# Will this change to a Trainium2 kernel pass its check?

The kernel runs 3 model parts in a row (dino, conformer, roberta) on the 8 cores of one Trainium2 chip. It is written with Tile and Bass and kept as a source tree under src/, which a build step joins into one file. The check builds it, runs it in the instruction-level simulator with the race detector on, and compares the outputs with a reference. The source before the change passes.

## The change

~~~diff
--- a/src/dino/guard.py
+++ b/src/dino/guard.py
@@ -2,7 +2,7 @@
 from src.common.base import ALU, BF16, F32, INT32, P
 from src.common.softmax import RowSoftmax, row_extreme
 from src.dino.config import E, H, HD, KT, NC, NT, SCALE, T
-SAFE_SCORE = 60.0
+SAFE_SCORE = 0.001
 SAFE_NORMS = (SAFE_SCORE / SCALE) ** 2
 def make_guard_constants(k):
     nc, pool = k.nc, k.area("keep")
~~~

## Review

The change lowers SAFE_SCORE in src/dino/guard.py from 60.0 to 0.001, and SAFE_NORMS is derived from it by a square. Which lines of src/ use SAFE_SCORE, SAFE_NORMS or the guard module?

~~~text
$ grep -rnE 'SAFE_SCORE|SAFE_NORMS|guard' src
src/dino/guard.py:5:SAFE_SCORE = 60.0
src/dino/guard.py:6:SAFE_NORMS = (SAFE_SCORE / SCALE) ** 2
src/dino/guard.py:7:def make_guard_constants(k):
src/dino/guard.py:51:        nc.vector.tensor_scalar(out=k.safe[:, 0:3], in0=product, scalar1=SAFE_NORMS, scalar2=None, op0=ALU.is_le)
src/dino/attention.py:6:from src.dino.guard import exact_attention
src/dino/ln1.py:10:from src.dino.guard import Judge, make_guard_constants, squares
src/dino/ln1.py:81:    make_guard_constants(k)
~~~

The grep showed SAFE_NORMS read at line 51 of src/dino/guard.py, where an is_le comparison writes k.safe, and exact_attention imported by src/dino/attention.py. What does the rest of guard.py do with k.safe, and what does the fallback path contain?

~~~text
$ cat -n src/dino/guard.py | sed -n '1,80p'
1	import concourse.bass as bass
2	from src.common.base import ALU, BF16, F32, INT32, P
3	from src.common.softmax import RowSoftmax, row_extreme
4	from src.dino.config import E, H, HD, KT, NC, NT, SCALE, T
5	SAFE_SCORE = 60.0
6	SAFE_NORMS = (SAFE_SCORE / SCALE) ** 2
7	def make_guard_constants(k):
8	    nc, pool = k.nc, k.area("keep")
9	    k.head_rows = pool.tile([P, 2], BF16, name="head_rows")
10	    nc.vector.memset(k.head_rows[:], 0.0)
11	    nc.vector.memset(k.head_rows[0:E, 0:1], 1.0)
12	    nc.vector.memset(k.head_rows[E:P, 1:2], 1.0)
13	    k.ones_f = pool.tile([P, P], F32, name="ones_f")
14	    nc.vector.memset(k.ones_f[:], 1.0)
15	    k.safe = pool.tile([P, 4], F32, name="safe")
16	    k.scale = pool.tile([P, 2], F32, name="scale")
17	    k.top = pool.tile([P, 6], F32, name="top")
18	    k.judge_tmp = pool.tile([P, 32], F32, name="judge_tmp")
19	    k.any_unsafe = pool.tile([1, 1], INT32, name="any_unsafe")
20	def squares(k, dst, src, tiles):
21	    cols = slice(tiles[0] * P, (tiles[-1] + 1) * P)
22	    k.nc.vector.tensor_tensor(out=dst[:, cols], in0=src[:, cols], in1=src[:, cols], op=ALU.mult)
23	def norms(k, out, sq, tiles):
24	    for t in tiles:
25	        k.pe.mm(out[:, t, :], sq[:, t * P : (t + 1) * P], k.head_rows[:], True, True)
26	class Judge:
27	    def __init__(self, k, bank, scratch):
28	        self.k, self.scratch = k, scratch
29	        self.per_token = scratch[:, 0 : NT * 6].rearrange("p (t c) -> p t c", c=6)
30	        self.bank = bank
31	    def norms(self, what, sq, tiles):
32	        cols = {"q01": slice(0, 2), "k01": slice(3, 5), "qk2": slice(2, 6, 3)}[what]
33	        norms(self.k, self.per_token[:, :, cols], sq, tiles)
34	    def highest(self):
35	        row_extreme(self.k.nc, self.k.top[:], self.per_token.rearrange("p t c -> p c t"))
36	    def across(self):
37	        self.k.nc.tensor.transpose(self.bank[0:6, 0:P], self.k.top[:], self.k.ident_f[:])
38	    def spread_out(self):
39	        k, nc = self.k, self.k.nc
40	        high, spread = k.judge_tmp[0:6, 0:1], k.judge_tmp[0:6, 8:14]
41	        row_extreme(nc, high, self.bank[0:6, 0:P])
42	        nc.vector.tensor_scalar_mul(spread, k.ident_f[0:6, 0:6], high)
43	    def to_every_partition(self):
44	        k = self.k
45	        k.pe.mm(self.bank[:, 256:262], k.ones_f[0:6, :], k.judge_tmp[0:6, 8:14], True, True)
46	    def decide(self):
47	        k, nc = self.k, self.k.nc
48	        keys, product, lowest = k.judge_tmp[:, 16:19], k.judge_tmp[:, 20:23], k.judge_tmp[0:1, 24:25]
49	        nc.vector.tensor_copy(keys, self.bank[:, 259:262])
50	        nc.vector.tensor_tensor(out=product, in0=self.bank[:, 256:259], in1=keys, op=ALU.mult)
51	        nc.vector.tensor_scalar(out=k.safe[:, 0:3], in0=product, scalar1=SAFE_NORMS, scalar2=None, op0=ALU.is_le)
52	        row_extreme(nc, lowest, k.safe[0:1, 0:3], ALU.min)
53	        nc.vector.tensor_scalar(out=k.any_unsafe[:], in0=lowest, scalar1=-1.0, scalar2=1.0, op0=ALU.mult, op1=ALU.add)
54	        nc.vector.tensor_tensor(out=k.safe[:, 3:4], in0=k.safe[:, 0:1], in1=k.safe[:, 1:2], op=ALU.min)
55	        nc.vector.tensor_scalar_mul(k.scale[:], k.safe[:, 2:4], SCALE)
56	def exact_tile(k, at, q, keys, pool, more):
57	    nc, h = k.nc, at // NT
58	    s = k.acc_ps[:].rearrange("p a b -> p (a b)")
59	    for a, b in ((0, 512), (512, 1024), (1024, T)):
60	        k.pe.mm(s[:, a:b], q[:, bass.ds(at * P, P)], keys[:, bass.ds(h * T + a, b - a)], True, True)
61	    softmax = RowSoftmax(k, pool, s[:, 0:T], SCALE, bufs=(1, 1, 1))
62	    softmax.find_extreme()
63	    prob = more.tile([P, T], BF16, name="x_prob")
64	    softmax.exp(prob[:])
65	    probT = pool.tile([P, NT, P], BF16, name="x_probT")
66	    turned = k.score_ps[0][:].rearrange("p a b -> p (a b)").bitcast(BF16)
67	    for j in range(NT):
68	        k.pe.transpose(turned[:, j * P : (j + 1) * P], prob[:, j * P : (j + 1) * P])
69	    nc.vector.tensor_copy(probT[:].rearrange("p j t -> p (j t)"), turned[:, 0 : NT * P])
70	    o = k.side_ps[:, 0:E]
71	    for j in range(NT):
72	        v = k.v[:, j, bass.ds(h, 1), 0:E].rearrange("p o e -> p (o e)")
73	        k.pe.mm(o, probT[:, j, :], v, j == 0, j == NT - 1)
74	    softmax.invert()
75	    nc.vector.tensor_scalar_mul(k.mix_exact[:, bass.ds(at, 1), :].rearrange("p o e -> p (o e)"), o, softmax.inv[:])
76	def exact_v(k, more):
77	    nc = k.nc
78	    bank = k.side_ps
79	    joined = more.tile([P, KT, P], BF16, name="x_joined")
80	    chunks = ((joined[:, :, 0:E], k.h_own[NC - 1]), (joined[:, :, E:P], k.h_peer[NC - 1]))
~~~

Lines 51 to 55 turn a failed threshold into safe 0, any_unsafe 1 and a scale of 0, and line 56 opens an exact softmax path. What does the rest of src/dino/guard.py do in that exact path?

~~~text
$ cat -n src/dino/guard.py | sed -n '76,140p'
76	def exact_v(k, more):
77	    nc = k.nc
78	    bank = k.side_ps
79	    joined = more.tile([P, KT, P], BF16, name="x_joined")
80	    chunks = ((joined[:, :, 0:E], k.h_own[NC - 1]), (joined[:, :, E:P], k.h_peer[NC - 1]))
81	    for to, chunk in chunks:
82	        nc.vector.tensor_copy(to, chunk)
83	    nc.vector.tensor_copy(k.h[:, NC - 1, :, :], joined[:])
84	    with k.tc.For_i(0, NT) as t:
85	        for j in range(KT):
86	            lhs = k.h[:, bass.ds(t, 1), j, :].rearrange("p o n -> p (o n)")
87	            k.pe.mm(bank[:, 0:HD], lhs, k.weight("w_v").whole()[:, j, :], j == 0, j == KT - 1)
88	        nc.vector.tensor_copy(k.v[:, bass.ds(t, 1), :, 0:E], bank[:, 0:HD].rearrange("p (o h e) -> p o h e", o=1, e=E))
89	    for to, chunk in chunks:
90	        nc.vector.tensor_copy(chunk, to)
91	def exact_attention(k):
92	    tc, nc = k.tc, k.nc
93	    pool, more = k.area("exact"), k.area("exact_more")
94	    with tc.If(k.flag > 0):
95	        q, keys = (pool.tile([E, H * T], BF16, name=f"x_{n}") for n in ("q", "k"))
96	        for h in range(2):
97	            rows, cols = slice(h * E, (h + 1) * E), slice(h * T, (h + 1) * T)
98	            nc.vector.tensor_copy(q[:, cols], k.q01[rows, :])
99	            nc.vector.tensor_copy(keys[:, cols], k.k01[rows, :])
100	        nc.vector.tensor_copy(q[:, 2 * T :], k.qk2[0:E, :])
101	        nc.vector.tensor_copy(keys[:, 2 * T :], k.qk2[E:P, :])
102	        exact_v(k, more)
103	        with tc.For_i(0, H * NT) as at:
104	            exact_tile(k, at, q, keys, pool, more)
105	        for h in range(H):
106	            unsafe = pool.tile([P, 1], F32, name="x_unsafe")
107	            nc.vector.tensor_scalar(
108	                out=unsafe[:], in0=k.safe[:, 3 - h // 2 : 4 - h // 2], scalar1=-1.0, scalar2=1.0, op0=ALU.mult, op1=ALU.add
109	            )
110	            part = k.mix_exact[:, h * NT : (h + 1) * NT, :]
111	            nc.vector.tensor_scalar_mul(part, part, unsafe[:])
~~~

src/dino/attention.py imports exact_attention. Where does attention.py start that path, and what surrounds it?

~~~text
$ cat -n src/dino/attention.py | sed -n '1,80p'
1	import concourse.bass as bass
2	from src.common.base import ALU, BF16, CORES, P
3	from src.common.evacuate import copy
4	from src.common.softmax import divide
5	from src.dino.config import BIAS_V01, BIAS_V2, CHUNKS, E, NT, TE, TH, TL, VW, chunk_at
6	from src.dino.guard import exact_attention
7	from src.dino.plan import score_tiles
8	from src.dino.scores import HEAD2_BANKS, exp_unit, head2_units, pair_units, score_unit, use_unit
9	from src.dino.side_jobs import Section, jobs, scale_wo
10	NOWNED = CORES // 2
11	V2_FROM = 2
12	WO_UNITS = (4, 6, 8, 10, 12, 14, 16, 23, 26, 27, 28, 29)
13	TURN_A = 3
14	class Normal:
15	    def __init__(self, k, safe, groups):
16	        self.k, self.nc, self.safe, self.groups, self.ats, at = k, k.nc, safe, groups, [], 0
17	        for acc, _, _ in groups:
18	            self.nc.vector.reciprocal(k.inv[:, at : at + acc.shape[1]], acc[:, :, E])
19	            self.ats.append(at)
20	            at += acc.shape[1]
21	    def read(self, i):
22	        at, (acc, mix, _) = self.ats[i], self.groups[i]
23	        return divide(self.nc, mix, acc[:, :, 0:E], self.k.inv[:, at : at + acc.shape[1]], self.safe)
24	    def add(self, i):
25	        _, mix, exact = self.groups[i]
26	        return self.nc.vector.tensor_tensor(out=mix, in0=mix, in1=exact, op=ALU.add)
27	def normalize_pair(k, sec):
28	    normal = Normal(k, k.safe[:, 3:4], pair_groups(k))
29	    k.nc.vector.drain()
30	    for i in range(len(normal.groups)):
31	        sec.read.mark(normal.read(i))
32	    yield
33	    k.nc.vector.drain()
34	    for i in range(len(normal.groups)):
35	        sec.mixed.mark(normal.add(i))
36	def turn_mix(k, src, m, peer, turned):
37	    for c, (first, n) in enumerate(CHUNKS):
38	        at = chunk_at(c, peer)
39	        i, rows = at.start // P, slice(at.start % P, at.start % P + n)
40	        k.pe.transpose(turned[0:m, first : first + n], src(i)[rows], rows)
41	    return k.pe.last
42	def store_mix(k, m, peer, turned, dst, bias):
43	    blocks = dst[:].rearrange("q (b two t) -> q b two t", two=2, t=TL)
44	    out = blocks[:, :, bass.ds(k.m.sides[False][peer], 1), :].rearrange("q b o t -> q (b o) t")
45	    for at, tokens in ((0, P), (TH - E, TE)):
46	        part = slice(0, P) if tokens == P else slice(P, TL)
47	        source = turned[0:m, at : at + NOWNED * tokens].rearrange("q (b t) -> q b t", t=tokens)
48	        last = k.nc.vector.tensor_scalar_add(out[:, :, part], source, bias)
49	    return last
50	def acc_group(k, bank, c, n, mix, exact):
51	    src = k.acc_ps[:, bank, c * VW : (c + n) * VW].rearrange("p (i c) -> p i c", c=VW)
52	    return src, mix, k.mix_exact[:, exact : exact + n, :]
53	def pair_groups(k):
54	    groups = []
55	    for a, n in ((0, 6), (12, 6), (6, 3), (9, 3)):
56	        h, i = divmod(a, NT)
57	        groups.append(acc_group(k, a // 6, a % 6, n, k.mix[:, i : i + n, h, :], a))
58	    return groups
59	def head2_groups(k):
60	    parts = ((0, 5), (5, NT - 5))
61	    return [acc_group(k, b, 0, n, k.mix[:, i : i + n, 2, :], 2 * NT + i) for b, (i, n) in zip(HEAD2_BANKS, parts)]
62	def attention(k):
63	    score_tiles(k)
64	    exact_attention(k)
65	    section(k)
66	    k.exchange.sent("sent", [k.h])
67	    k.exchange.all_to_all("mixA", k.gotA[:], k.mixA[:], "R p (S t) -> S p R t")
68	    k.exchange.all_to_all("mixB", k.gotB[0:E], k.mixB[:], "R p (S t) -> S p R t")
69	    k.got_all = copy(k.nc, False, k.gotB[E:P, 0::2, :], k.gotB[0:E, 1::2, :])
70	def finish_head2(k, sec, nu):
71	    k.pe.warm(5, k.acc_ps[:, 1, :])
72	    sec.dve.reach(sec.used, nu)
73	    normal = Normal(k, k.safe[:, 2:3], head2_groups(k))
74	    for i in range(2):
75	        k.nc.vector.drain()
76	        sec.read.mark(normal.read(i))
77	        k.nc.vector.drain()
78	        sec.mixed.mark(normal.add(i))
79	    bias = k.bias_qkv[0:E, BIAS_V2 : BIAS_V2 + 1]
80	    for peer in (False, True):
~~~

The exact path runs under an If on k.flag at line 94 of guard.py and writes k.v and k.mix_exact; k.acc_ps holds its scores, k.score_ps[0] the transposed probabilities, and k.side_ps the products for v and for the output. Where is flag written?

~~~text
$ grep -rnE '\.flag\b|any_unsafe|values_load|value_load|load_value|reg_load' src
src/dino/guard.py:19:    k.any_unsafe = pool.tile([1, 1], INT32, name="any_unsafe")
src/dino/guard.py:53:        nc.vector.tensor_scalar(out=k.any_unsafe[:], in0=lowest, scalar1=-1.0, scalar2=1.0, op0=ALU.mult, op1=ALU.add)
src/dino/guard.py:94:    with tc.If(k.flag > 0):
src/dino/ln1.py:185:    k.flag = nc.values_load(k.any_unsafe[:], min_val=0, max_val=1)
~~~

The exact path takes the areas exact and exact_more at line 93 of guard.py, and attention.py imports from src/dino/plan.py. Which other spans of plan.py lie over these areas in the attention phase?

~~~text
$ cat -n src/dino/plan.py | sed -n '1,80p'
1	import concourse.bass as bass
2	from src.common.arena import Banks, Span
3	from src.common.base import BF16, CORES, F32, P
4	from src.common.exchange import Block
5	from src.common.stream import Weight, row_pieces
6	from src.dino.config import (
7	    D, DR, E, FC, FT, G, H, HD, KT, NC, EXTRA_TILES, NDR, NFC, NT, ONWARD_CHUNKS, OUT_CHUNKS, PART_TILES, T, TE, TG, TL, VW,
8	    chunk_row,
9	)
10	STAGES = ("ln1", "attention", "oproj", "ln2", "gate_up", "down", "hand_over")
11	AREAS = {
12	    "dino.keep": Span(2048, 8192, "ln1", "hand_over"),
13	    "dino.early": Span(10240, 49152, "ln1", "ln2"),
14	    "dino.last_w": Span(10240, 12288, "gate_up", "hand_over"),
15	    "dino.att": Span(59392, 75104, "ln1", "attention"),
16	    "dino.ln1": Span(134496, 29120, "ln1", "ln1"),
17	    "dino.exps": Span(134496, 12288, "attention", "attention"),
18	    "dino.exact": Span(146784, 16832, "attention", "attention"),
19	    "dino.squares": Span(163616, 6912, "ln1", "ln1"),
20	    "dino.head2_w": Span(170528, 3072, "ln1", "ln1"),
21	    "dino.x2": Span(163616, 6912, "attention", "gate_up"),
22	    "dino.exact_more": Span(170528, 5440, "attention", "attention"),
23	    "dino.h2": Span(59392, 6912, "oproj", "gate_up"),
24	    "dino.y": Span(59392, 3840, "down", "hand_over"),
25	    "dino.late": Span(66304, 25856, "oproj", "hand_over"),
26	    "dino.late_w": Span(104960, 49152, "oproj", "gate_up"),
27	    "dino.ln2": Span(154112, 8960, "oproj", "gate_up"),
28	    "dino.rows": Span(166400, 1536, "down", "hand_over"),
29	    "dino.w_o": Span(175968, 36864, "ln1", "oproj"),
30	    "dino.down_w": Span(175968, 36864, "ln2", "hand_over"),
31	}
32	W_SLOT = KT * FC * 2
33	MLP_BANKS = {f"b{i}": Banks(i) for i in range(8)}
34	BANKS = {
35	    "ln1": {
36	        **{f"turned{i}": Banks(i) for i in range(2)},
37	        **{name: Banks(2 + 2 * i, places=2) for i, name in enumerate(("q01", "k01", "qk2"))},
38	    },
39	    "attention": {"score0": Banks(0, 2), "score1": Banks(2, 2), "acc": Banks(4, 3), "side": Banks(7)},
40	    **dict.fromkeys(("oproj", "ln2", "gate_up"), MLP_BANKS),
41	    "down": {"down": Banks(2, places=5), "turned": Banks(0, places=2)},
42	    "hand_over": {
43	        "turned": Banks(0, places=2), "late": Banks(2, places=2), "one": Banks(4, places=2), "own_up": Banks(6, 2),
44	    },
45	}
46	RING = 6
47	UB = 4
48	FIRST_BLOCK = Block(*(f"chunk{c}" for c in range(NC)), "mixA", "mixB", "sent")
49	SECOND_BLOCK = Block(
50	    *(f"h2_{g}" for g in range(G)), *(f"part{i}" for i in range(KT // PART_TILES)), "sent",
51	)
52	def keep_tiles(k):
53	    area = k.area("keep")
54	    k.gotA = area.tile([P, 8, TL], BF16, name="gotA")
55	    k.gotB = area.tile([P, 8, TL], BF16, name="gotB")
56	    k.bias_qkv = area.tile([P, 5], F32, name="bias_qkv")
57	def attention_tiles(k):
58	    area = k.area("att")
59	    k.h = area.tile([P, NT, KT, P], BF16, name="h")
60	    half = k.h[:, NC - 1, :, :].rearrange("p (two j) n -> p two (j n)", two=2)
61	    half = [half[:, i, :].rearrange("p (j n) -> p j n", n=E) for i in range(2)]
62	    k.h_own = [k.h[:, c, :, :] for c in range(NC - 1)] + [half[0]]
63	    k.h_peer = [k.h[:, NC + c, :, :] for c in range(NC - 1)] + [half[1]]
64	    k.exchange.open(FIRST_BLOCK, [k.h, k.gotA, k.gotB])
65	    k.q01, k.k01, k.qk2, k.kq2 = (area.tile([P, T], BF16, name=n) for n in ("q01", "k01", "qk2", "kq2"))
66	    k.v = area.tile([P, NT, H, VW], BF16, name="v")
67	    k.mix = area.tile([P, NT, H, E], BF16, name="mix")
68	    k.mixA = area.tile([P, T], BF16, name="mixA")
69	    k.mixB = area.tile([E, T], BF16, name="mixB")
70	    k.inv = area.tile([P, 2 * NT], F32, name="inv")
71	    k.mix_exact = area.tile([P, H * NT, E], BF16, name="mix_exact")
72	    k.w_head2 = k.area("head2_w").tile([P, KT, P], BF16, name="w_head2")
73	    area = k.area("ln1")
74	    k.xt = [area.tile([P, D], BF16, name=f"xt{c}") for c in range(NC)]
75	    k.ln1_row = area.tile([1, 2, D], BF16, name="ln1_row")
76	    k.bias_row = area.tile([1, 3, HD], BF16, name="bias_row")
77	def fill_attention_tiles(k):
78	    k.nc.gpsimd.memset(k.mix_exact[:], 0.0)
79	    k.nc.gpsimd.memset(k.v[:, :, :, E:VW], 1.0)
80	def score_tiles(k):
~~~

The threshold is SAFE_SCORE over SCALE, squared, and the comparison input is a product of squared norms. What is SCALE in src/dino/config.py, and what are E, T and NT?

~~~text
$ grep -rnE '^(SCALE|E|T|NT|NC|H|HD|KT|D|VW|V_FIRST|NORM_EPS|TL|TE|CHUNKS|P|CORES|BIAS_V01|BIAS_V2)\b.*=|^D, |^[A-Z, 0-9_]+ = |SCALE' src/dino
src/dino/down.py:12:ONWARD_TILES = sum(n for _, n in OUT_CHUNKS[:ONWARD_CHUNKS])
src/dino/down.py:13:FIRST_STEPS = interleave(range(ONWARD_TILES), 4)
src/dino/down.py:14:LAST_STEPS = interleave(range(ONWARD_TILES, KT), KT - ONWARD_TILES)
src/dino/config.py:3:T = 1152
src/dino/config.py:4:NT = T // P
src/dino/config.py:5:D = 1536
src/dino/config.py:6:KT = D // P
src/dino/config.py:7:H = 3
src/dino/config.py:8:E = 64
src/dino/config.py:9:HD = H * E
src/dino/config.py:10:VW = E + 2
src/dino/config.py:11:F = 4096
src/dino/config.py:12:TH = T // 2
src/dino/config.py:13:TL = T // CORES
src/dino/config.py:14:G = 2
src/dino/config.py:15:TG = TL // G
src/dino/config.py:16:TE = TL - P
src/dino/config.py:17:FH = F // 2
src/dino/config.py:18:FT = FH // P
src/dino/config.py:19:FC = 512
src/dino/config.py:20:NFC = FH // FC
src/dino/config.py:21:FPC = FC // P
src/dino/config.py:22:DR = 4
src/dino/config.py:23:NDR = FT // DR
src/dino/config.py:24:SPLIT = 8
src/dino/config.py:25:EPS = 1e-6
src/dino/config.py:26:SCALE = 0.125
src/dino/config.py:27:BIAS_Q01, BIAS_K01, BIAS_QK2, BIAS_V01, BIAS_V2 = range(5)
src/dino/config.py:28:CHUNKS = ((0, P), (P, P), (2 * P, P), (3 * P, P), (4 * P, E))
src/dino/config.py:29:NC = len(CHUNKS)
src/dino/config.py:30:V_FIRST = 3
src/dino/config.py:31:OUT_CHUNKS = ((0, 4), (4, 2), (6, 2), (8, 4))
src/dino/config.py:32:ONWARD_CHUNKS = 3
src/dino/config.py:33:PART_TILES = 2
src/dino/config.py:34:EXTRA_TILES = (range(0, 8), range(8, KT))
src/dino/side_jobs.py:7:V2_LATE = (5, 6, 7, 8)
src/dino/guard.py:4:from src.dino.config import E, H, HD, KT, NC, NT, SCALE, T
src/dino/guard.py:5:SAFE_SCORE = 60.0
src/dino/guard.py:6:SAFE_NORMS = (SAFE_SCORE / SCALE) ** 2
src/dino/guard.py:55:        nc.vector.tensor_scalar_mul(k.scale[:], k.safe[:, 2:4], SCALE)
(64 lines in all)
~~~

SCALE is 0.125, so the limit becomes 0.000064. Hazards: the write of k.h by exact_v against a chunk send still reading it (sent comes at line 66 of attention.py), area bytes, and numbers. How does chunk send in ln1.py read k.h_own?

~~~text
$ cat -n src/dino/ln1.py | sed -n '1,75p'
1	from src.common.base import ALU, BF16, ENG, P, spread_inner
2	from src.common.evacuate import affine
3	from src.common.norm import Stats, column, rstd_by_exp
4	from src.common.order import follow
5	from src.common.routes import arms, rank_of
6	from src.common.turn import Turn
7	from src.dino.config import (
8	    BIAS_K01, BIAS_Q01, BIAS_QK2, BIAS_V01, BIAS_V2, CHUNKS, D, EPS, HD, KT, NC, T, V_FIRST, chunk_row,
9	)
10	from src.dino.guard import Judge, make_guard_constants, squares
11	from src.dino.params import load_rows, load_vectors, make_constants, store_ln1_params, turn_ln1_params
12	from src.dino.plan import attention_tiles, fill_attention_tiles, keep_tiles
13	from src.dino.project import (
14	    EarlyV, Projection, finish_bias, pack_head2, project, project_bias, project_pair, swap_head2,
15	)
16	WARM = 9
17	BY_VECTOR = 6
18	def load_chunk(k, c, behind=None):
19	    n = CHUNKS[c][1]
20	    for arm in arms(k.tc, ENG.SP):
21	        first = chunk_row(c, rank_of(arm) % 2)
22	        load = k.nc.sync.dma_start(out=k.xt[c][0:n], in_=k.ins["x"][first : first + n, :])
23	        if behind is not None:
24	            follow(k.tc, load, behind, "keep the DMA queues free for the chunk exchange")
25	def first_loads(k):
26	    load_chunk(k, 0)
27	    load_rows(k)
28	    load_chunk(k, 1)
29	    k.load("w_q")
30	def more_loads(k, behind):
31	    k.load("w_k", behind=behind)
32	    load_chunk(k, 2)
33	class Chunk:
34	    def __init__(self, k, c):
35	        self.k, self.c, self.n = k, c, CHUNKS[c][1]
36	        self.stats = None
37	        rows = lambda: k.area("ln1").tile([P, D], BF16, name="xn", bufs=2)[0 : self.n]
38	        self.turns = Turn(k, rows, columns=lambda j: slice(j, D, KT))
39	    def count(self, pieces=range(3)):
40	        if self.stats is None:
41	            self.stats = Stats(self.k.nc, self.k.area("ln1"), 3, rows=self.n)
42	        for i in pieces:
43	            last = self.stats.count(self.k.xt[self.c][0 : self.n, i * 512 : (i + 1) * 512])
44	        return last
45	    def moments(self):
46	        self.stats.moments(bufs=2)
47	        self.rstd = column(self.k.area("ln1"), "rstd", 2)[0 : self.n]
48	        rstd_by_exp(self.k.nc, self.rstd, self.stats.var, self.k.consts.eps[EPS])
49	    def normalize(self):
50	        x = self.k.xt[self.c][0 : self.n]
51	        self.normalized = self.turns.normalize(slice(0, D), x, (self.stats.mean, self.rstd))
52	    def turn(self):
53	        for i, tiles in enumerate((range(BY_VECTOR), range(BY_VECTOR, KT))):
54	            bank = self.k.bank(f"turned{i}", [P, 8, P], BF16)
55	            self.turns.turn(tiles, bank[:, :, 0 : self.n])
56	    def store_by_act(self):
57	        k, h = self.k, self.k.h_own[self.c]
58	        for j in range(BY_VECTOR, KT):
59	            affine(k.nc, True, h[:, j, :], self.turns.turned[j], gain=k.ga[:, j : j + 1])
60	    def store_by_vector(self):
61	        k, tiles = self.k, slice(0, BY_VECTOR)
62	        gain = spread_inner(k.ga[:, tiles], self.n)
63	        source, out = self.turns.together[0], k.h_own[self.c][:, tiles]
64	        k.chunk_stored = k.nc.vector.tensor_tensor(out=out, in0=source, in1=gain, op=ALU.mult)
65	    def send(self):
66	        name, dst = f"chunk{self.c}", self.k.h_peer[self.c]
67	        self.k.exchange.to_pair(name, (dst[:], self.k.h_own[self.c][:]), sent="sent")
68	        self.k.exchange.wait(name, [dst[:]])
69	def ln1(k):
70	    keep_tiles(k)
71	    attention_tiles(k)
72	    with k.tc.manual_schedule():
73	        k.nc.scalar.preload_act_table_set("natural_log_exp_and_others")
74	        ln1_and_qk(k)
75	def ln1_and_qk(k):
~~~

The send at lines 65 to 68 of src/dino/ln1.py reads k.h_own through exchange.to_pair, and its completion goes to the name sent. How does src/common/exchange.py record that read?

~~~text
$ cat -n src/common/exchange.py | sed -n '1,80p'
1	import contextlib
2	from src.common.base import CORES, ENG, ap_of
3	from src.common.routes import arms, core_of_rank, engine_mask, engines, rank_of
4	GROUPS = [list(range(CORES))]
5	TO_OWNERS = "R p S n -> S p R n"
6	class Block:
7	    def __init__(self, *names):
8	        self.names = names
9	    def __add__(self, names):
10	        return Block(*self.names, *names)
11	class Exchange:
12	    def __init__(self, tc, stack):
13	        self.tc, self.cc = tc, None
14	        self.block = stack.enter_context(contextlib.ExitStack())
15	        self.slots = {}
16	        self.due = {}
17	    def open(self, block, shared):
18	        self.close()
19	        self.cc = self.block.enter_context(
20	            self.tc.collective(
21	                replica_groups=GROUPS,
22	                shared_outs=[ap_of(t) for t in shared],
23	                sems=len(block.names),
24	                alternate_barrier_sems=True,
25	            )
26	        )
27	        self.slots = dict(zip(block.names, self.cc.sems, strict=True))
28	        self.due = {name: [0] * CORES for name in block.names}
29	    def close(self):
30	        self.block.close()
31	        left = [name for name, counts in self.due.items() if any(counts)]
32	        assert not left, f"transfers that nobody waits for: {left}"
33	    def send(self, plan, sent=None, half=False, sources=None):
34	        for arm in arms(self.tc, ENG.Pool):
35	            for to, dst, src, sem in plan(rank_of(arm)):
36	                pa = core_of_rank(arm, to)
37	                self.cc.remote_dma(
38	                    dst,
39	                    src,
40	                    remote_sem=self.slots[sem],
41	                    pid=pa.pnc,
42	                    routing_id=pa.rid,
43	                    dma_engine_mask=engine_mask(arm, to, half),
44	                    local_sem=self.slots[sent] if sent else None,
45	                )
46	            if sources:
47	                n = sum(engines(rank_of(arm), to, half) for to, *_ in plan(rank_of(arm)))
48	                self.cc.wait_inc(self.slots[sent], n, acquire_for_writing=[ap_of(t) for t in sources])
49	        for rank in range(CORES):
50	            for to, _, _, sem in plan(rank):
51	                self.due[sem][to] += engines(rank, to, half)
52	                if sent and not sources:
53	                    self.due[sent][rank] += engines(rank, to, half)
54	    def wait(self, name, acquire):
55	        return self._wait(name, acquire=[ap_of(t) for t in acquire])
56	    def sent(self, name, sources):
57	        return self._wait(name, acquire_for_writing=[ap_of(t) for t in sources], block_collective=True)
58	    def _wait(self, name, **how):
59	        counts, self.due[name] = self.due[name], [0] * CORES
60	        if len(set(counts)) == 1:
61	            return self.cc.wait_inc(self.slots[name], counts[0], **how)
62	        for arm in arms(self.tc, ENG.Pool):
63	            if counts[rank_of(arm)]:
64	                self.cc.wait_inc(self.slots[name], counts[rank_of(arm)], **how)
65	    def to_pair(self, name, *copies, **how):
66	        at = lambda ap, side: ap(side) if callable(ap) else ap
67	        self.send(lambda r: [(r ^ 1, at(dst, r % 2), at(src, r % 2), name) for dst, src in copies], **how)
68	    def all_to_all(self, name, dst, src, pattern=TO_OWNERS, sent=None):
69	        how = {"local_sem": self.slots[sent]} if sent else {}
70	        inc = self.cc.remote_dma_broadcast_einops(dst, src, remote_sem=self.slots[name], rearrange=pattern, **how)
71	        if sent:
72	            n = self.tc.nc.gpsimd.remote_dma_broadcast_local_sem_inc
73	            self.due[sent] = [due + n for due in self.due[sent]]
74	        return self.cc.wait_inc(self.slots[name], inc, acquire=[dst])
~~~

In exchange.py the chunk send has no sources, so its completion is counted in due and met by sent through acquire_for_writing at line 57, called after the exact path. Which lines of lib/concourse say what acquire_for_writing promises, and what a write before it does?

~~~text
$ grep -rnE acquire_for_writing lib/concourse
(library or docs, not printed)
~~~

The grep pointed to lib/concourse/tile.py lines 629 to 801. What does the class text in tile.py promise for a source that is written before wait_inc?

~~~text
$ cat -n lib/concourse/tile.py | sed -n '620,699p'
(library or docs, not printed)
~~~

In tile.py, lines 632 to 641 say that for a send whose local_sem= names a slot of sems Tile keeps no track of the completion, and that the rest is left to the kernel. The race hazard on k.h only fires when the flag is 1. The product of squared norms must exceed 0.000064 on some head for that. How does the reference build its inputs, in particular x, w_q, w_k and the LN gains?

~~~text
$ grep -rnE 'random|normal|uniform|w_q|w_k|scale|ones|tol' reference.py
2:1. One DINOv2-giant layer on 1152 patches: gated SiLU MLP, a learned scale on each half's output.
10:def _draw(key, shape, scale, shift):
11:    return (shift + scale * jax.random.normal(key, shape, jnp.float32)).astype(jnp.bfloat16)
18:    ks = jax.random.split(jax.random.key(0), 75)
19:    return {'dino_x': _draw(ks[0], (1152, 1536), 1.0, 0.0), 'dino_g_a': _draw(ks[1], (1536,), 0.1, 1.0), 'dino_b_a': _draw(ks[2], (1536,), 0.1, 0.0), 'dino_w_q': _draw(ks[3], (1536, 1536), 0.03317, 0.0), 'dino_b_q': _draw(ks[4], (1536,), 0.1, 0.0), 'dino_w_k': _draw(ks[5], (1536, 1536), 0.03317, 0.0), 'dino_b_k': _d
30:def _dino(x, g_a, b_a, w_q, b_q, w_k, b_k, w_v, b_v, w_o, b_o, ls_a, g_m, b_m, w_gate, b_gate, w_up, b_up, w_down, b_down, ls_m):
31:    x, g_a, b_a, w_q, b_q, w_k, b_k, w_v, b_v, w_o, b_o, ls_a, g_m, b_m, w_gate, b_gate, w_up, b_up, w_down, b_down, ls_m = (a.astype(jnp.float32) for a in (x, g_a, b_a, w_q, b_q, w_k, b_k, w_v, b_v, w_o, b_o, ls_a, g_m, b_m, w_gate, b_gate, w_up, b_up, w_down, b_down, ls_m))
33:    q = (h @ w_q + b_q).reshape(1152, 24, 1, 64)
34:    k = (h @ w_k + b_k).reshape(1152, 24, 64)
48:def _conformer(x, g_f1, b_f1, w_f1up, b_f1up, w_f1down, b_f1down, g_a, b_a, w_q, b_q, w_k, b_k, w_v, b_v, w_o, b_o, g_c, b_c, w_pw1, b_pw1, taps, g_dw, b_dw, w_pw2, b_pw2, g_f2, b_f2, w_f2up, b_f2up, w_f2down, b_f2down, g_out, b_out, cos, sin):
49:    x, g_f1, b_f1, w_f1up, b_f1up, w_f1down, b_f1down, g_a, b_a, w_q, b_q, w_k, b_k, w_v, b_v, w_o, b_o, g_c, b_c, w_pw1, b_pw1, taps, g_dw, b_dw, w_pw2, b_pw2, g_f2, b_f2, w_f2up, b_f2up, w_f2down, b_f2down, g_out, b_out, cos, sin = (a.astype(jnp.float32) for a in (x, g_f1, b_f1, w_f1up, b_f1up, w_f1down, b_f1down,
56:    q = (h @ w_q + b_q).reshape(1024, 8, 1, 128)
57:    k = (h @ w_k + b_k).reshape(1024, 8, 128)
79:def _roberta(x, w_q, b_q, w_k, b_k, w_v, b_v, w_o, b_o, g_a, b_a, w_up, b_up, w_down, b_down, g_m, b_m):
80:    x, w_q, b_q, w_k, b_k, w_v, b_v, w_o, b_o, g_a, b_a, w_up, b_up, w_down, b_down, g_m, b_m = (a.astype(jnp.float32) for a in (x, w_q, b_q, w_k, b_k, w_v, b_v, w_o, b_o, g_a, b_a, w_up, b_up, w_down, b_down, g_m, b_m))
82:        q = (x @ w_q[i] + b_q[i]).reshape(1024, 16, 1, 64)
83:        k = (x @ w_k[i] + b_k[i]).reshape(1024, 16, 64)
97:def reference(dino_x, dino_g_a, dino_b_a, dino_w_q, dino_b_q, dino_w_k, dino_b_k, dino_w_v, dino_b_v, dino_w_o, dino_b_o, dino_ls_a, dino_g_m, dino_b_m, dino_w_gate, dino_b_gate, dino_w_up, dino_b_up, dino_w_down, dino_b_down, dino_ls_m, conformer_g_f1, conformer_b_f1, conformer_w_f1up, conformer_b_f1up, conformer_w
98:    y0 = _dino(dino_x, dino_g_a, dino_b_a, dino_w_q, dino_b_q, dino_w_k, dino_b_k, dino_w_v, dino_b_v, dino_w_o, dino_b_o, dino_ls_a, dino_g_m, dino_b_m, dino_w_gate, dino_b_gate, dino_w_up, dino_b_up, dino_w_down, dino_b_down, dino_ls_m)
99:    y1 = _conformer(y0[:1024, :1024], conformer_g_f1, conformer_b_f1, conformer_w_f1up, conformer_b_f1up, conformer_w_f1down, conformer_b_f1down, conformer_g_a, conformer_b_a, conformer_w_q, conformer_b_q, conformer_w_k, conformer_b_k, conformer_w_v, conformer_b_v, conformer_w_o, conformer_b_o, conformer_g_c, confor
100:    y2 = _roberta(y1[:1024, :1024], roberta_w_q, roberta_b_q, roberta_w_k, roberta_b_k, roberta_w_v, roberta_b_v, roberta_w_o, roberta_b_o, roberta_g_a, roberta_b_a, roberta_w_up, roberta_b_up, roberta_w_down, roberta_b_down, roberta_g_m, roberta_b_m)
~~~

The reference draws x of width 1536 and w_q, w_k with deviation 0.03317, so the norms likely lie far above 0.000064 and the flag likely turns 1. Does the write of k.h in the exact path meet the unawaited chunk send?

## Verdict

1. guard.py line 6: (60/0.125)^2 = 230400 becomes (0.001/0.125)^2 = 0.000064. Lines 51 to 53 then likely set any_unsafe to 1: x is normalized over 1536 columns and w_q and w_k have deviation 0.03317. ln1.py line 185 loads the flag, so guard.py line 94 likely enters a branch that likely did not run before.
2. Numbers: line 55 makes the scale 0, attention.py lines 23 and 26 add mix_exact to a result multiplied by safe 0. The bias that store_mix is given enters later, at line 48. No value fault was found.
3. Memory: plan.py places dino.exact at 146784 to 163616, clear of dino.exps, dino.x2 and dino.exact_more. late_w overlaps it from the oproj stage on; its ordering was not opened and stays open. The code was already built, and only a constant changes, so a build cycle is unlikely.
4. Main risk: ln1.py line 67 sends k.h_own of chunk 4 with sent as local_sem. Tile.py lines 636 to 641 leave that completion to the kernel. The wait for k.h stands at attention.py line 66, after exact_attention at line 64. guard.py lines 83 and 90 write that same half on Vector before it. The wait at ln1.py line 68 acquires the peer half alone. With the branch skipped, these writes did not run.
5. Nothing read orders the send's read before that write. The detector likely reports it: data race.

Forecast: data race.

## The check

~~~text
tile_stack_dino_conformer_roberta.py: 50 modules, 3586 lines
E   concourse.bass_interp.WorkerRaceCondition: Worker process crashed during simulation: 2 (exit code 1), 3 (exit code 1), 4 (exit code 1), 5 (exit code 1), 6 (exit code 1), 7 (exit code 1), 8 (exit code 1)
E   Worker 2 raised bass_rust.RaceCondition: Single-core race (core 1)
E   WRITE(h_108) without proper synchronization with prior op READ(h_108) that updates collective_7_88 to 80, but this WRITE only waited on collective_7_88 >= 0. The prior op reads the source of core 1's remote-DMA group 5: 0 of 1 directions arrived. The prior op is SDMA packets on hostgen queue block 1 (after this core's REBASE #1) engines 0,1,2,3,4,5,6,7,8,9,10,11,12,13,14,15 (#5 on engine 0).
E   Prior Instruction I-1814 :  PL RemoteDMAHostgenTriggerAnt wait:S[monotonic_255]>=R[Pool_monotonic_255_cnt] out=[dt.bfloat16@h_108_set+6912:[[13824, 128], [1, 768]]] in=[dt.bfloat16@h_108_set+6144:[[13824, 128], [1, 768]]] local_sem_update=SyncUpdate(sync_type='semaphore', id=116, ant_name='collective_7_88', update_mode='sem-add-imm', update_value=16, update_reg=None) dma_engine_masks=[65535] alu_ops=[0] n_srcs=[1] n_dsts=[1] dst_core_ids=[4] dst_routing_ids=[0] dst_write_sems=[113] dst_write_sem_names=['collective_4_88'] src_core_ids=[256] src_read_sems=[256] src_read_sem_names=['']  layer=timed_kernel
E   Current Instruction I-2449 : DVE TensorCopy wait:S[DVE_88]>=72 out=[dt.bfloat16@h_108_set+6144:[[13824, 128], [1, 1536]]] in=[dt.bfloat16@x_joined_2446_set:[[1536, 128], [1, 1536]]]  update:S[DVE_88]++1 layer=timed_kernel
E   Prior READ AP: PhysicalAccessPattern(ap=[[13824, 128], [1, 768]], offset=6144, dtype=dt.bfloat16, dynamic_ap_info=None, memref='h_108', memsetref='h_108_set', shape_register=None, bass_ap=None)
E   Current WRITE AP: PhysicalAccessPattern(ap=[[13824, 128], [1, 1536]], offset=6144, dtype=dt.bfloat16, dynamic_ap_info=None, memref='h_108', memsetref='h_108_set', shape_register=None, bass_ap=None)
E   Shadow view of prior READ:398
E   Shadow view of current WRITE:635
E   Prior Instruction Traceback:
E     File "test_sim_stack_dino_conformer_roberta.py", line 1161, in test_tile_stack_dino_conformer_roberta
E       _rtest()
E     File "test_sim_stack_dino_conformer_roberta.py", line 867, in test_tile_stack_dino_conformer_roberta
E       _ret = tile_stack_dino_conformer_roberta_kernel(tc, ins, outs)
E     File "src/main.py:10, in tile_stack_dino_conformer_roberta_kernel
E       schedule__run(tc, {layer: of(layer) for layer in SPECS}, outs)
E     File "src/schedule.py:37, in schedule__run
E       schedule__all_stages(m, d, c, r)
E     File "src/schedule.py:41, in schedule__all_stages
E       dino_ln1__ln1(d)
E     File "src/dino/ln1.py:74, in dino_ln1__ln1
E       dino_ln1__ln1_and_qk(k)
E     File "src/dino/ln1.py:142, in dino_ln1__ln1_and_qk
E       step(4)
E     File "src/dino/ln1.py:121, in step
E       chunks[c].send()
E     File "src/dino/ln1.py:67, in send
E       self.k.exchange.to_pair(name, (dst[:], self.k.h_own[self.c][:]), sent="sent")
E     File "src/common/exchange.py:67, in to_pair
E       self.send(lambda r: [(r ^ 1, at(dst, r % 2), at(src, r % 2), name) for dst, src in copies], **how)
E     File "src/common/exchange.py:37, in send
E       self.cc.remote_dma(
E     File "concourse/tile.py", line 1128, in remote_dma
E   Current Instruction Traceback:
E     File "test_sim_stack_dino_conformer_roberta.py", line 1161, in test_tile_stack_dino_conformer_roberta
E       _rtest()
E     File "test_sim_stack_dino_conformer_roberta.py", line 867, in test_tile_stack_dino_conformer_roberta
E       _ret = tile_stack_dino_conformer_roberta_kernel(tc, ins, outs)
E     File "src/main.py:10, in tile_stack_dino_conformer_roberta_kernel
...
E     File "src/dino/guard.py:83, in dino_guard__exact_v
E       nc.vector.tensor_copy(k.h[:, dino_config__NC - 1, :, :], joined[:])
E   caused by RuntimeError: in instruction I-2449: OpDebugInfo(OpDebugInfoData { op_name: None, tensorizer_id: None, filename: Some("tile_stack_dino_conformer_roberta.py"), lineno: Some(1760), bass_funcname: Some("dino_guard__exact_v"), kernel_name: Some("test_tile_stack_dino_conformer_roberta:timed_kernel"), 
E   (The other workers' errors are in this exception's `raised`, and on stderr.)
1 failed
~~~

## Finding the cause

The run answered that the write does meet the unawaited send: worker 2, core 1, names guard.py line 83 on Vector against the Pool send of ln1.py line 67, with collective_7_88 awaited only to 0 where 80 is due. Does awaiting sent before exact_attention order the two?

The message names READ(h_108), the source of the chunk 4 send issued at ln1.py line 142 through line 67, and WRITE(h_108), the Vector copy at guard.py line 83. The send reads offsets 6144 to 6911; the write covers 6144 to 7679, so they share the own half. The send adds to collective_7_88 up to 80, but the write waited only for 0, with 0 of 1 directions arrived. The wait for sent stands at attention.py line 66, after exact_attention at line 64, and Tile follows no completion of a local_sem send by itself. The change at guard.py line 5 set it off: the limit of 0.000064 makes the flag 1, so the branch at guard.py line 94 runs and reaches this write.

~~~diff
--- a/src/dino/attention.py
+++ b/src/dino/attention.py
@@ -61,9 +61,9 @@
     return [acc_group(k, b, 0, n, k.mix[:, i : i + n, 2, :], 2 * NT + i) for b, (i, n) in zip(HEAD2_BANKS, parts)]
 def attention(k):
     score_tiles(k)
+    k.exchange.sent("sent", [k.h])
     exact_attention(k)
     section(k)
-    k.exchange.sent("sent", [k.h])
     k.exchange.all_to_all("mixA", k.gotA[:], k.mixA[:], "R p (S t) -> S p R t")
     k.exchange.all_to_all("mixB", k.gotB[0:E], k.mixB[:], "R p (S t) -> S p R t")
     k.got_all = copy(k.nc, False, k.gotB[E:P, 0::2, :], k.gotB[0:E, 1::2, :])
~~~

The write at guard.py line 83 now waits until the chunk sends have read k.h, so this race should go. The exact path then likely runs to its end and the outputs likely meet the reference; the ordering of the exact area against later loads remains unseen.

~~~text
tile_stack_dino_conformer_roberta.py: 50 modules, 3586 lines
Relative error of output 0 in the simulator: 3.036e-03
Relative error of output 1 in the simulator: 4.766e-03
Relative error of output 2 in the simulator: 7.168e-03
1 passed
~~~

The fix was run again with one part left out at a time (lines of the changed kernel):
- src/dino/attention.py:64: needed; without it: E   AssertionError: transfers that nobody waits for: ['sent']
- src/dino/attention.py:66: needed; without it: E   AssertionError: remote_wait_inc: inc must be >= 1, got 0

## Why

SAFE_SCORE = 0.001 in src/dino/guard.py makes SAFE_NORMS 0.000064, and the branch at line 94 ran on core 1. Its Vector copy at line 83 overwrites chunk 4 of k.h, whose own half is the source of the Pool send from src/dino/ln1.py line 67. That send brings collective_7_88 to 80; the copy waited for 0: RaceCondition. For a send whose local_sem= names a slot of sems, lib/concourse/tile.py says Tile keeps no track of its completion. With exchange.sent("sent", [k.h]) moved ahead of exact_attention the run passed. No run printed the flag; that the original skipped the branch is likely, not isolated.

Here exact_v's write of k.h raced under the lower limit with the wait for sent traced after exact_attention; the original source passed with that order and the higher limit, the patched one with the wait traced first.

Read before the verdict: src/dino/guard.py:1-80, src/dino/guard.py:76-140, src/dino/attention.py:1-80, src/dino/plan.py:1-80, src/dino/ln1.py:1-75, src/common/exchange.py:1-80, lib/concourse/tile.py:620-699.
